# Will this change to a Trainium2 kernel pass its check?

The kernel runs 3 model parts in a row (llama1b, internvit, internlm) on the 8 cores of one Trainium2 chip. It is written with Tile and Bass and kept as a source tree under src/, which a build step joins into one file. The check builds it, runs it in the instruction-level simulator with the race detector on, and compares the outputs with a reference. The source before the change passes.

## The change

~~~diff
--- a/src/orders.py
+++ b/src/orders.py
@@ -7,6 +7,6 @@
 LAYER2 = "r5 Q0 R3 / Q1"
 LAYER2B = """
     [ S0 D0 S1 v0 D1 c40 M0 c41 T0 S2 D2 M1 c42 T1 S3 D3 V0 M2 c43 T2 S4 D4 V1 X0 M3 c44 T3 V2 X1 W0 M4 V3 c45 T4 X2 W1 X3 c46 V4 W2
-    W3 X4 c47 W4 Y0 Y1 e0 r8 r9 N0 r12 P0 c52 c53 U0 c54 c55 ] G0 b1 U1 U2 Z0 y0 U3 Y2 b2 G1 / z0"""
+    W3 X4 c47 W4 Y0 Y1 r8 e0 N0 r9 r12 P0 c52 c53 U0 c54 c55 ] G0 b1 U1 U2 Z0 y0 U3 Y2 b2 G1 / z0"""
 LAST = "G2 G3 G4 K0 K1 K2 Z1 b3 K3 Z2 b4 J0 J1 O0 b5 O1 b6"
 
--- a/src/steps.py
+++ b/src/steps.py
@@ -51,16 +51,16 @@
     elif step == "A0":
         more(e, held, 1, e.at["o2", "got"])
     elif step == "B0":
-        more(e, held, 1, e.at["h0", "got"])
+        more(e, held, 2, e.at["h0", "got"])
         middle.load(e, pid, 1)
     elif step == "B1":
         more(e, held, len(held), e.at["h1", "got"])
     elif step == "W5":
         attention.send(e, 3)
-        e.pool.wait(e.stream.mark["w_up", 2])
+        e.pool.wait(e.stream.mark["w_gate", 4])
         attention.send(e, 4)
         attention.send(e, 5)
-        more(e, held, 4, e.at["o5", "got"])
+        more(e, held, 3, e.at["o5", "got"])
         through = [lane.last() for lane in (e.pe, e.act, e.dve, e.pool)]
         e.stream.join(12, *through)
         e.stream.join(13, *through)
@@ -85,9 +85,16 @@
 }
 TABLES = {"N0": GELU}
 def after_late(e, step):
+    probes = {"W4": ["o24"], "P0": ["h30", "h31a", "h31"], "J1": ["d41"]}
+    def probe():
+        for n in probes.get(step, ()):
+            sem, count = e.at[n, "got"]
+            for c in range(count - 14, count + 1, 2):
+                e.pool.eng.wait_ge(sem, c)
     halves = {"R": f"r{2 * int(step[1:]) + 1}"}.get(step[0], step)
     if halves in SENDS:
         SENDS[halves](e)
+    probe()
     if step in TABLES:
         e.nc.scalar.preload_act_table_set(TABLES[step])
     if step == "N0":
~~~

## Review

The change reorders r8, e0, r9 in LAYER2B, alters two more() counts and a pool wait in W5, and adds pool probes. What do the steps around these lines in src/steps.py do?

~~~text
$ cat -n src/steps.py | sed -n '1,80p'
1	from src.common import consts, rank0, vectors, warm
2	from src.internlm import down as lm_down
3	from src.internlm import fold as lm_fold
4	from src.internlm import front as lm_front
5	from src.internlm import tail as lm_tail
6	from src.internlm import up as lm_up
7	from src.internvit import attention as iv_attention
8	from src.internvit import down as iv_down
9	from src.internvit import fold as iv_fold
10	from src.internvit import front as iv_front
11	from src.internvit import middle as iv_middle
12	from src.internvit import project as iv_project
13	from src.internvit import tail as iv_tail
14	from src.internvit import up as iv_up
15	from src.llama import attention, early, front, hidden, middle, rotary, tail
16	EARLY = {
17	    "N": early.norm, "P": early.spread, "F": front.columns, "f": front.factors, "Q": front.project, "q": front.queries, "y": front.queries_first, "z": front.queries_last, "k": front.keys_values, "R": rotary.products,
18	    "h": rotary.sums, "H": rotary.heads, "S": attention.scores, "D": attention.maxima, "J": attention.maxima_first, "K": attention.maxima_last,
19	    "M": attention.max_rows, "T": attention.weights, "t": attention.mask, "V": attention.values, "X": attention.columns, "W": attention.output,
20	    "A": middle.residual, "C": middle.factors, "E": middle.scale, "B": middle.spread, "G": lambda e, j: hidden.run(e, 0, j), "I": lambda e, j: hidden.run(e, 1, j),
21	    "g": lambda e, j: hidden.gate(e, 0, j), "u": lambda e, j: hidden.up(e, 0, j), "p": lambda e, j: hidden.multiply(e, 0, j), "w": warm.keep,
22	    "a": lambda e, j: hidden.part(e, 0, j, "gate", range(8)), "b": lambda e, j: hidden.part(e, 0, j, "gate", range(8, 16)),
23	    "c": lambda e, j: hidden.part(e, 0, j, "up", range(8)), "d": lambda e, j: hidden.part(e, 0, j, "up", range(8, 16)), "s": lm_fold.run,
24	}
25	LATE = {
26	    "L": tail.left, "a": tail.sum_left, "n": iv_front.norm, "p": iv_front.spread, "R": lambda e, i: (tail.right(e, 2 * i), tail.right(e, 2 * i + 1)), "r": tail.right, "c": tail.right_piece, "Y": tail.sum_right,
27	    "Q": iv_project.run, "v": iv_project.value_rows, "S": iv_attention.scores, "D": iv_attention.maxima, "M": iv_attention.max_rows,
28	    "T": iv_attention.weights, "V": iv_attention.values, "X": iv_attention.columns, "W": iv_attention.output,
29	    "e": iv_middle.early, "N": iv_middle.norm, "P": iv_middle.spread, "U": iv_up.run, "G": iv_down.run, "Z": iv_tail.run,
30	    "b": rank0.part, "w": warm.keep, "s": lm_fold.run, "y": lm_front.norm, "z": lm_front.spread, "K": lm_up.run, "J": lm_down.run, "O": lm_tail.run,
31	}
32	EXP, LN_EXP, GELU = "exp_and_others", "natural_log_exp_and_others", "gelu_apprx_tanh_and_others"
33	def more(e, held, n, *marks):
34	    e.sp.wait(*marks)
35	    e.stream.want(*held[:n])
36	    del held[:n]
37	def after_early(e, step, pid, held):
38	    if step == "k0":
39	        consts.picker(e)
40	    elif step == "F2":
41	        rotary.load(e, 3, 6, e.nc.sync)
42	        vectors.load_biases(e)
43	        vectors.load_gains(e, [n for n in vectors.GAINS if n != "llama1b_g_a"], e.nc.sync)
44	        more(e, held, 1, e.at["hE", "got"])
45	        middle.load(e, pid, 0)
46	        more(e, held, 2)
47	    elif step == "Q2":
48	        consts.bias_rows(e)
49	    elif step == "W0":
50	        vectors.turn_biases(e)
51	    elif step == "A0":
52	        more(e, held, 1, e.at["o2", "got"])
53	    elif step == "B0":
54	        more(e, held, 1, e.at["h0", "got"])
55	        middle.load(e, pid, 1)
56	    elif step == "B1":
57	        more(e, held, len(held), e.at["h1", "got"])
58	    elif step == "W5":
59	        attention.send(e, 3)
60	        e.pool.wait(e.stream.mark["w_up", 2])
61	        attention.send(e, 4)
62	        attention.send(e, 5)
63	        more(e, held, 4, e.at["o5", "got"])
64	        through = [lane.last() for lane in (e.pe, e.act, e.dve, e.pool)]
65	        e.stream.join(12, *through)
66	        e.stream.join(13, *through)
67	    elif step == "I0":
68	        tail.clear(e)
69	        iv_fold.load(e, 0, [e.at["columns", 1]])
70	    elif step == "I3":
71	        iv_fold.run(e, 0)
72	        iv_fold.load(e, 1, [e.at["fold", 0]])
73	    elif step == "s1":
74	        iv_fold.run(e, 1)
75	    elif step == "s3":
76	        lm_fold.release(e, 0)
77	    elif step == "I7":
78	        e.at["hTB free"] = e.pe.last()
79	        e.nc.scalar.preload_act_table_set(LN_EXP)
80	SENDS = {
~~~

The second half of src/steps.py holds after_late, where the change inserts probes. Which sends and table loads follow which step there?

~~~text
$ cat -n src/steps.py | sed -n '81,160p'
81	    "L2": lambda e: tail.send_left(e, 0), "L4": lambda e: tail.send_left(e, 1), "L5": lambda e: tail.send_left(e, 2),
82	    "b0": lambda e: tail.send_right(e, 0, 2), "r7": lambda e: tail.send_right(e, 2, 4), "r9": lambda e: tail.send_right(e, 4, 5),
83	    **{f"W{u}": lambda e, u=u: iv_attention.send(e, u, u + 1) for u in range(5)},
84	    "G0": lambda e: (iv_down.send(e, 0, 1), tail.send_right(e, 5, 7)), "G2": lambda e: iv_down.send(e, 1, 3), "G4": lambda e: iv_down.send(e, 3, 5),
85	}
86	TABLES = {"N0": GELU}
87	def after_late(e, step):
88	    halves = {"R": f"r{2 * int(step[1:]) + 1}"}.get(step[0], step)
89	    if halves in SENDS:
90	        SENDS[halves](e)
91	    if step in TABLES:
92	        e.nc.scalar.preload_act_table_set(TABLES[step])
93	    if step == "N0":
94	        e.exchange.credit("part2 free", [e.arena.h3Tb[:]], [e.at[o, "sent"] for o in ("o20", "o21", "o22", "o23", "o24")])
95	    if step == "L2":
96	        iv_front.ones(e)
97	        iv_fold.biases(e)
98	    elif step == "p1":
99	        lm_fold.release(e, 1, e.at["h21", "got"])
100	    elif step == "Q1":
101	        e.stream.release("w2_qkv", e.at["qkv2", 1])
102	    elif step == "c55":
103	        e.exchange.credit("hid free", [t[:] for t in (e.arena.h4T, e.arena.recv4a, e.arena.recv4b, e.arena.y4)], [e.at["down"]])
104	    elif step == "b2":
105	        lm_down.residual(e)
106	def run_early(e, order, pid, held):
107	    for step in order.split():
108	        EARLY[step[0]](e, int(step[1]))
109	        after_early(e, step, pid, held)
110	def run_late(e, order):
111	    for step in order.split():
112	        if step == "/":
113	            e.leave()
114	            continue
115	        if step in "[]":
116	            e.kept = e.banks.keep(1 if step == "[" else 0)
117	            continue
118	        LATE[step[0]](e, int(step[1:]))
119	        after_late(e, step)
~~~

Which files make up src/, so that the names used by the change can be traced to their definitions?

~~~text
$ wc -l src/*
    1 src/NAME
  206 src/build.py
   15 src/common/arena.py
   27 src/common/banks.py
   17 src/common/config.py
   40 src/common/consts.py
   22 src/common/env.py
   22 src/common/exchange.py
   30 src/common/lanes.py
   25 src/common/matmul.py
   34 src/common/mix.py
    8 src/common/names.py
   43 src/common/norm.py
   95 src/common/places.py
   59 src/common/rank0.py
   35 src/common/rows.py
   35 src/common/sections.py
   11 src/common/shards.py
   70 src/common/softmax.py
   46 src/common/stream.py
   24 src/common/turn.py
   34 src/common/vectors.py
   13 src/common/warm.py
    2 src/internlm/config.py
   29 src/internlm/down.py
   23 src/internlm/fold.py
   24 src/internlm/front.py
   10 src/internlm/plan.py
   14 src/internlm/tail.py
   16 src/internlm/up.py
   21 src/internvit/attention.py
    5 src/internvit/config.py
   18 src/internvit/down.py
   28 src/internvit/fold.py
   20 src/internvit/front.py
   27 src/internvit/middle.py
    9 src/internvit/plan.py
   53 src/internvit/project.py
   16 src/internvit/spread.py
   14 src/internvit/tail.py
   35 src/internvit/up.py
   35 src/llama/attention.py
    4 src/llama/config.py
   32 src/llama/early.py
   65 src/llama/front.py
   26 src/llama/hidden.py
   60 src/llama/middle.py
   17 src/llama/plan.py
   35 src/llama/rotary.py
   69 src/llama/tail.py
    6 src/main.py
   11 src/orders.py
   49 src/schedule.py
  119 src/steps.py
 1804 total
~~~

The listing names stream, exchange, lanes and schedule among its files. In src/steps.py, more() waits on sp and then wants held[:n]. How do want, join, mark and release in src/common/stream.py work?

~~~text
$ cat -n src/common/stream.py | sed -n '1,46p'
1	SHARING = 26
2	class Stream:
3	    def __init__(self, e, tensors, now):
4	        self.e, self.tensors, self.gates = e, tensors, {}
5	        self.queue, self.free, self.slot_of, self.mark, self.n = [], [(s, ()) for s in range(now)], {}, {}, 0
6	        self.touched = set()
7	    def want(self, *loads):
8	        self.queue += loads
9	        self.feed()
10	    def feed(self):
11	        e = self.e
12	        while self.queue and self.free:
13	            key, parts = self.queue.pop(0)
14	            s, marks = self.free.pop(0)
15	            self.n += 1
16	            e.sp.wait(*marks)
17	            if self.n > SHARING or s not in self.gates:
18	                self.gates[s] = e.gate(f"load{self.n:02d}", [self.tensors[s]])
19	            gate = self.gates[s]
20	            how = {} if key[0] == "x" or key in ("w_q", "w_kv", "w_o") else dict(max_dma_last_dim=2048)
21	            for i, (out, src) in enumerate(parts(self.tensors[s])):
22	                if i and key == "w_q":
23	                    gate = e.gate(f"load{self.n:02d}b", [self.tensors[s]])
24	                e.nc.sync.dma_start(out=out, in_=src, **how).then_inc(gate.sem, 16)
25	                self.mark[key] = self.mark[key, i] = gate.raise_by(16)
26	            self.slot_of[key] = s
27	            self.touched.add(s)
28	    def tensor(self, key):
29	        self.touched.add(self.slot_of[key])
30	        return self.tensors[self.slot_of[key]]
31	    def release(self, key, *marks):
32	        self.free.append((self.slot_of[key], marks))
33	        self.feed()
34	    def join(self, slot, *marks):
35	        self.free.append((slot, marks))
36	        self.feed()
37	def view(slot, shape, at=0):
38	    n = 1
39	    for s in shape:
40	        n *= s
41	    names = "abcd"[: len(shape)]
42	    return slot[:, at : at + n].rearrange(f"p ({' '.join(names)}) -> p {' '.join(names)}", **dict(zip(names, shape)))
43	def features(w, k):
44	    return w.rearrange("(p k) n -> p k n", k=k)
45	def blocks(w):
46	    return w.rearrange("(k p) n -> p k n", p=128)
~~~

Stream pairs queued loads with free slots in order, and a feed without either does nothing; mark holds the last gate count under the key. Where does src/schedule.py build held, and in what order do loads stand?

~~~text
$ cat -n src/schedule.py | sed -n '1,49p'
1	from concourse import mybir
2	from src import orders, steps
3	from src.common import consts, rank0, vectors, warm
4	from src.common.env import Env
5	from src.common.names import BF
6	from src.common.sections import section
7	from src.internlm import plan as lm_plan
8	from src.internvit import plan as iv_plan
9	from src.llama import early, plan, rotary
10	def start(e):
11	    loads = [*plan.loads(e.ins), *iv_plan.loads(e.ins), *lm_plan.loads(e.ins)]
12	    e.stream.want(loads[0])
13	    vectors.load_gains(e, ["llama1b_g_a"], e.nc.scalar)
14	    rotary.load(e, 0, 3, e.nc.scalar)
15	    early.load(e)
16	    warm.start(e, 12)
17	    e.nc.scalar.preload_act_table_set(steps.EXP)
18	    consts.fill(e)
19	    consts.fixed(e)
20	    e.sp.wait(e.at["queued"])
21	    e.stream.want(*loads[1 : plan.FIRST])
22	    return loads[plan.FIRST :]
23	def in_flight(*parts):
24	    return [way + part for way in ("got_", "sent_") for part in parts]
25	def run(tc, ins, outs):
26	    e = Env(tc, ins, outs)
27	    nc = tc.nc
28	    e.y = rank0.buffers(nc, BF)
29	    queues = {mybir.EngineType.SP, mybir.EngineType.Activation}
30	    with tc.manual_schedule(engines=queues):
31	        with section(e, "main", ["load31", "load32", "load33", *in_flight("r0", "r2")]):
32	            held = start(e)
33	            pid = nc.sync.partition_id()
34	            steps.run_early(e, orders.ATTENTION1 + " " + orders.HIDDEN, pid, held)
35	            steps.run_late(e, orders.HAND_OVER)
36	            steps.run_late(e, orders.LAYER2)
37	        rank0.store(e, nc.sync, pid, "y0a")
38	        with section(e, "layer2", in_flight("y0c", "h4", "x4")):
39	            steps.run_late(e, orders.LAYER2B)
40	        rank0.store(e, nc.sync, pid, "y0b")
41	        with section(e, "last", [f"got_{p}" for p in ("y1a", "y1b", "y2a", "y2b")], e.pool):
42	            e.dve.mark(nc.vector.memset(e.arena.small2[:, 60:61], 0.0))
43	            steps.run_late(e, orders.LAST)
44	            e.sp.wait(e.at["m3", "got"])
45	        rank0.store(e, nc.sync, pid, "y0c")
46	        rank0.store(e, nc.sync, pid, "y1a")
47	        rank0.store(e, nc.sync, pid, "y1b")
48	        for side in range(2):
49	            rank0.store_side(e, nc.sync, pid, side)
~~~

Nothing printed so far shows the early orders in full. In which order do A0, B0, B1 and W5 stand in src/orders.py, and where do the late steps W4, P0 and J1 fall?

~~~text
$ cat -n src/orders.py | sed -n '1,11p'
1	ATTENTION1 = """
2	    F0 N0 w5 y0 w2 P0 f0 z0 F1 k0 R0 f1 Q1 h0 H0 F2 R1 f2 S0 h1 Q2 D0 H1 R2 M0 S1 D1 T0 t0 Q3 h2 H2 M1 V0 R3 S2 X0 h3 D2 T1 t1 Q4 M2
3	    V1 H3 R4 W0 X1 T2 t2 h4 W1 V2 S3 X2 H4 D3 W2 S4 D4 q5 M3 k5 R5 T3 t3 h5 A0 H5 M4 C0 V3 E0 T4 B0 t4 X3 S5 D5 V4 W3 M5 X4 T5 t5
4	    W4 V5 a0 X5 c0 W5 b0 d0 p0 G1"""
5	HIDDEN = "g2 g3 u2 p2 u3 p3 A1 C1 E1 g4 B1 g5 u4 p4 u5 p5 g6 g7 u6 p6 u7 p7 I0 I1 I2 I3 I4 s0 I5 s1 I6 s2 s3 I7"
6	HAND_OVER = "L1 s4 L2 s5 L3 s6 L4 s7 L5 a0 n0 R0 p0 r2 a1 n1 r3 r4 p1 b0"
7	LAYER2 = "r5 Q0 R3 / Q1"
8	LAYER2B = """
9	    [ S0 D0 S1 v0 D1 c40 M0 c41 T0 S2 D2 M1 c42 T1 S3 D3 V0 M2 c43 T2 S4 D4 V1 X0 M3 c44 T3 V2 X1 W0 M4 V3 c45 T4 X2 W1 X3 c46 V4 W2
10	    W3 X4 c47 W4 Y0 Y1 e0 r8 r9 N0 r12 P0 c52 c53 U0 c54 c55 ] G0 b1 U1 U2 Z0 y0 U3 Y2 b2 G1 / z0"""
11	LAST = "G2 G3 G4 K0 K1 K2 Z1 b3 K3 Z2 b4 J0 J1 O0 b5 O1 b6"
~~~

Nothing printed so far shows how an exchange counts. Which semaphore and count does e.at[name, "got"] carry in src/common/exchange.py?

~~~text
$ cat -n src/common/exchange.py | sed -n '1,22p'
1	from src.common.names import ALL
2	class Exchange:
3	    def __init__(self, e):
4	        self.e, self.first, self.sent = e, True, []
5	    def send(self, name, out, src, tensors, after, repeat=None, rearrange=None, **sizes):
6	        e = self.e
7	        got, sent = e.gate("got_" + name, tensors[:1]), e.gate("sent_" + name, tensors[1:])
8	        e.pool.wait(*after, *self.sent[:-3])
9	        extra = dict(bir_kernel_barrier=ALL) if self.first else {}
10	        self.first = False
11	        kind = dict(repeat=repeat) if repeat else dict(rearrange=rearrange)
12	        e.nc.gpsimd.remote_dma_broadcast_einops(out, src, remote_sem=got.sem, local_sem=sent.sem, sizes=sizes or None, **kind, **extra)
13	        e.at[name, "got"] = got.raise_by(16)
14	        e.at[name, "sent"] = sent.raise_by(e.nc.gpsimd.remote_dma_broadcast_local_sem_inc)
15	        self.sent.append(e.at[name, "sent"])
16	    def credit(self, name, buffers, after):
17	        e = self.e
18	        gate, said = e.gate("credit_" + name, []), e.gate("said_" + name, [])
19	        e.pool.wait(*after)
20	        word = e.nc.gpsimd.remote_sem_update_broadcast(gate.sem, said.sem, replica_group_size=8, release=buffers)
21	        e.at[name] = gate.raise_by(word.ins.remote_sem_inc())
22	        e.at[name, "sent"] = said.raise_by(word.ins.local_sem_inc())
~~~

want takes loads as sp reaches it; sends raise got by 16 and pool waits on earlier sends. Steps T4, B0, t4 stand before W5. Hazards: sp stalls at B0, pool stalls at w_gate 4, probe at partial counts. Which loads does src/llama/plan.py list?

~~~text
$ cat -n src/llama/plan.py | sed -n '1,17p'
1	from src.common.stream import blocks, features, view
2	FIRST = 5
3	def loads(ins):
4	    w = lambda name: ins["llama1b_w_" + name]
5	    x = lambda t: (("x", t), lambda s: [(s[:, 0:2048], ins["llama1b_x"][128 * t : 128 * t + 128, :])])
6	    out = [
7	        x(0),
8	        ("w_q", lambda s: [(view(s, [16, 256])[:, 8 * i : 8 * i + 8], features(w("q")[:, :], 16)[:, 8 * i : 8 * i + 8]) for i in range(2)]),
9	        x(1),
10	        ("w_kv", lambda s: [(view(s, [16, 64], 1024 * i), features(w(c)[:, :], 16)) for i, c in enumerate("kv")]),
11	        x(2),
12	        ("w_o", lambda s: [(view(s, [2, 2048]), blocks(w("o")[:, :]))]),
13	    ]
14	    for c, j in (("gate", 0), ("gate", 2), ("up", 0), ("up", 2), ("gate", 4), ("up", 4), ("gate", 6), ("up", 6)):
15	        out.append((("w_" + c, j), lambda s, c=c, j=j: [(view(s, [16, 256]), features(w(c)[:, 128 * j : 128 * j + 256], 16))]))
16	    down = lambda s, q: [(view(s, [8, 512]), blocks(w("down")[:, 512 * q : 512 * q + 512]))]
17	    return out + [(("w_down", q), lambda s, q=q: down(s, q)) for q in range(4)]
~~~

The plan starts with x0, w_q, x1, w_kv, x2, then holds w_o, gate 0, gate 2, up 0, up 2, gate 4, up 4, gate 6, up 6, four w_down. What slots does src/llama/front.py release or join, and after which marks?

~~~text
$ cat -n src/llama/front.py | sed -n '8,65p'
8	def factors(e, t):
9	    nc, a, act = e.nc, e.arena, e.act
10	    x, ss = e.stream.tensor(("x", t))[:, 0:WIDTH], a.small[:, t : t + 1]
11	    act.wait(e.stream.mark["x", t])
12	    e.at["squared", t] = act.mark(nc.scalar.activation(out=a.junk[:], in_=x, func=AF.Square, scale=WIDTH**-0.5, accum_out=ss))
13	    e.at["rs", t] = inv_rms(e, a.small[:, 8 + t : 9 + t], ss, e.at["squared", t])
14	    release(e, t)
15	def release(e, t):
16	    if ("squared", t) in e.at and ("x turned", t) in e.at:
17	        e.stream.release(("x", t), e.at["x turned", t], e.at["squared", t])
18	def columns(e, t):
19	    a, pe, dve = e.arena, e.pe, e.dve
20	    x, loaded = e.stream.tensor(("x", t))[:, 0:WIDTH], e.stream.mark["x", t]
21	    block, g = x.rearrange("p (f k) -> p k f", k=16), vectors.gain(e, "llama1b_g_a")
22	    for h in range(2):
23	        b = e.banks.next(pe)
24	        pe.wait(loaded, e.at["ident"])
25	        turned = turn(e, b, [block[:, 8 * h + k, :] for k in range(8)])
26	        dve.wait(turned, e.at["llama1b_g_a"], e.at.get(("qkv", t - 2)))
27	        out, ks = a.xT[:, t % 2, 8 * h : 8 * h + 8, :], slice(8 * h, 8 * h + 8)
28	        b.free, e.at["xT", t, h] = scaled(e, out, b.b[:].rearrange("p (k n) -> p k n", n=128), g[:, ks])
29	    e.at["x turned", t] = turned
30	    release(e, t)
31	def project(e, t):
32	    queries(e, t)
33	    keys_values(e, t)
34	def tokens(e, t, k):
35	    if t < DIRECT:
36	        return e.arena.xT[:, t % 2, k, :], e.at["xT", t, k // 8]
37	    return early.turned(e, t, k), e.at["hE", "got"]
38	def queries(e, t, part=slice(0, 16)):
39	    pe, wq = e.pe, view(e.stream.tensor("w_q"), [16, 256])
40	    if part.start == 0:
41	        e.at["q", t] = e.banks.next(pe)
42	    for k in range(16)[part]:
43	        x, ready = tokens(e, t, k)
44	        pe.wait(ready, e.stream.mark["w_q", k // 8])
45	        e.nc.tensor.matmul(out=e.at["q", t].f[:, 0:256], lhsT=x, rhs=wq[:, k, :], start=k == 0, stop=k == 15)
46	def queries_first(e, t):
47	    queries(e, t, slice(0, 8))
48	def queries_last(e, t):
49	    queries(e, t, slice(8, 16))
50	def keys_values(e, t):
51	    nc, a, pe, act = e.nc, e.arena, e.pe, e.act
52	    b, wkv = e.at["q", t], view(e.stream.tensor("w_kv"), [2, 16, 64])
53	    pe.wait(e.stream.mark["w_kv"])
54	    for k in range(16):
55	        ins = nc.tensor.matmul(out=b.f[:, 256:384], lhsT=tokens(e, t, k)[0], rhs=wkv[:, :, k, :], start=k == 0, stop=k == 15)
56	    e.at["qkv", t] = pe.mark(ins)
57	    if t == TILES - 1:
58	        e.stream.release("w_q", e.at["qkv", t])
59	        e.stream.release("w_kv", e.at["qkv", t])
60	        for slot in (10, 11):
61	            e.stream.join(slot, e.at["qkv", t])
62	    act.wait(e.at["qkv", t], e.at.get(("rs", t)), e.at.get(("turned", t - 2)))
63	    rs = a.small[:, 8 + t : 9 + t] if t < DIRECT else 1.0
64	    e.at["qk", t] = act.mark(nc.scalar.activation(out=a.qk[:, t % 2], in_=b.f[:, 0:320], func=AF.Copy, scale=rs))
65	    b.free = e.at["v", t] = act.mark(nc.scalar.activation(out=a.v[:, t, 0, 0:64], in_=b.f[:, 320:384], func=AF.Copy, scale=rs))
~~~

Slots come free for x after x turned and squared, and for w_q, w_kv, 10 and 11 after the last qkv; W5 joins 12 and 13. How many slots start free, and which memory do slots share, in src/common/places.py?

~~~text
$ cat -n src/common/places.py | sed -n '1,80p'
1	from math import prod
2	from src.common.names import BF, F32
3	SLOT, SLOTS = 8192, 12
4	NOW = 10
5	TOP = SLOT * SLOTS
6	LATE = (TOP + 96448, TOP + 104640)
7	PLAN = {
8	    "hE": (SLOT * NOW, [128, 8, 768], BF),
9	    "ident": (TOP, [128, 128], BF),
10	    "mask": (TOP + 256, [128, 128], BF),
11	    "pick": (TOP + 512, [128, 208], BF),
12	    "cols": (TOP + 928, [128, 8], F32),
13	    "gains": (TOP + 960, [128, 80], BF),
14	    "z": (TOP + 1312, [128, 2, 4, 65], BF),
15	    "small": (TOP + 2368, [128, 48], F32),
16	    "eps": (TOP + 2560, [128, 1], F32),
17	    "small2": (TOP + 112832, [128, 64], F32),
18	    "biased": (TOP + 113088, [128, 128], BF),
19	    "bias49": (TOP + 113344, [128, 32], BF),
20	    "half": (TOP + 113408, [128, 1], F32),
21	    "x1": (TOP + 2592, [128, 2048], F32),
22	    "own0": (TOP + 10784, [128, 2048], BF),
23	    "own1": (TOP + 86560, [128, 2048], BF),
24	    "y0": (TOP + 10784, [128, 2048], BF),
25	    "xn": (TOP + 14880, [128, 1024], BF),
26	    "junk": (TOP + 14880, [128, 2048], BF),
27	    "xn2": (TOP + 14880, [128, 1024], BF),
28	    "brow": (TOP + 16928, [33, 1024], BF),
29	    "hs": (TOP + 18976, [128, 2, 16, 48], BF),
30	    "vecrows": (TOP + 18976, [128, 128], BF),
31	    "hs2a": (TOP + 18976, [128, 8, 32], BF),
32	    "hs2b": (TOP + 19488, [128, 8, 48], BF),
33	    "hs3a": (TOP + 20256, [128, 8, 16], BF),
34	    "hs3b": (TOP + 20512, [128, 8, 64], BF),
35	    "hs4": (TOP + 21536, [128, 8, 16], BF),
36	    "blank": (TOP + 22048, [128, 512], BF),
37	    "hTA": (TOP + 22048, [128, 8, 768], BF),
38	    "silu": (TOP + 34336, [128, 2, 384], F32),
39	    "pT": (TOP + 37408, [128, 2, 6, 4, 128], BF),
40	    "xE": (TOP + 49696, [128, 2048], BF),
41	    "xnE": (TOP + 53792, [128, 2048], BF),
42	    "hsE": (TOP + 57888, [128, 48, 16], BF),
43	    "part": (TOP + 49696, [128, 3, 2048], BF),
44	    "recvA": (TOP + 61984, [128, 3, 2048], BF),
45	    "recvB": (TOP + 74272, [128, 3, 2048], BF),
46	    "xT": (TOP + 86560, [128, 2, 16, 128], BF),
47	    "qkT": (TOP + 94752, [128, 5, 768], BF),
48	    "v": (TOP + 102432, [128, 6, 1, 65], BF),
49	    "qk": (TOP + 103232, [128, 2, 5, 64], F32),
50	    "rot_a": (TOP + 105792, [128, 5, 64], F32),
51	    "rot_b": (TOP + 107072, [128, 5, 64], F32),
52	    "turned": (TOP + 108352, [128, 2, 5, 64], BF),
53	    "trig": (TOP + 109632, [128, 3, 6, 32], BF),
54	    "mix": (TOP + 110784, [128, 2, 4, 64], BF),
55	    "mixT": (TOP + 111808, [128, 2, 2, 128], BF),
56	    "hTB": (TOP + 37408, [128, 8, 768], BF),
57	    "hid": (TOP + 49696, [128, 8, 768], BF),
58	    "partL": (TOP + 61984, [128, 5, 1024], BF),
59	    "recvL": (TOP + 72224, [128, 5, 1024], BF),
60	    "recvR": (TOP + 22048, [128, 7, 1024], BF),
61	    "flat": (TOP + 91680, [128, 1024], BF),
62	    "h2Ta": (TOP + 36384, [128, 8, 256], BF),
63	    "h2Tb": (TOP + 40480, [128, 8, 384], BF),
64	    "v2": (TOP + 46624, [128, 5, 2, 65], BF),
65	    "v2T": (TOP + 47936, [128, 640], BF),
66	    "mix2": (TOP + 47936, [128, 2, 2, 64], BF),
67	    "mix2T": (TOP + 48448, [128, 2, 1, 128], BF),
68	    "q2T": (TOP + 82464, [128, 2, 640], BF),
69	    "k2T": (TOP + 85024, [128, 2, 640], BF),
70	    "p2T": (TOP + 66080, [128, 2, 5, 2, 128], BF),
71	    "part2": (TOP + 36384, [128, 5, 1024], BF),
72	    "recv2": (TOP + 72224, [128, 5, 1024], BF),
73	    "wo2": (TOP + 87584, [128, 1024], BF),
74	    "partR": (TOP + 89632, [128, 2, 1024], BF),
75	    "x1b": (TOP + 87584, [128, 1024], F32),
76	    "h3Ta": (TOP + 93728, [128, 8, 128], BF),
77	    "h3Tb": (TOP + 36384, [128, 8, 512], BF),
78	    "hid2": (TOP + 82464, [128, 4, 640], BF),
79	    "recvM": (TOP + 46624, [128, 1, 1024], BF),
80	    "partM": (TOP + 61984, [128, 5, 1024], BF),
~~~

Slots 0 to 9 start free, so w_gate 4 still gets slot 0, which x0 left; no arena row printed up to line 80 but hE lies below TOP. What do e0, N0 and P0 wait on and send?

~~~text
$ cat -n src/internvit/middle.py | sed -n '1,27p'
1	from src.common import rows
2	from src.common.norm import layer_norm
3	from src.internvit import spread as spreading
4	ROWS = slice(0, 112)
5	PIECES = [(u, f"o2{u}") for u in range(5)]
6	COLS = [slice(512 * q, 512 * q + 512) for q in range(2)]
7	def early(e, _=0):
8	    a, banks = e.arena, [e.banks.next(e.pe) for _ in range(2)]
9	    e.pe.wait(e.at["bias row"], e.at["bias rows"], e.at["y0 right", 0])
10	    pieces = lambda q: [(rows.first_row(u + 1), a.recv2[:, u, COLS[q]], e.at[name, "got"]) for u, name in PIECES]
11	    sums = rows.parts(e, *((b, pieces(q), (a.biased, a.y0[:, COLS[q]], False)) for q, b in enumerate(banks)), late=[e.at["o24", "got"]])
12	    next(sums)
13	    e.at["x1b sums"] = banks, sums
14	def norm(e, _=0):
15	    banks, sums = e.at["x1b sums"]
16	    e.at["normed3"] = layer_norm(e, list(zip([b.f[ROWS, :] for b in banks], next(sums))), ROWS, (512, 0), [e.at["turned h21"]])
17	def keep(e):
18	    for q, (b, lane) in enumerate(zip(e.at["x1b sums"][0], (e.dve, e.act))):
19	        lane.wait(e.at["2part", 4, "pe"], e.at["r2", "sent"])
20	        b.free = e.at["x1b", q] = lane.mark(lane.copy(e.arena.x1b[ROWS, COLS[q]], b.f[ROWS, :]))
21	def spread(e, _=0):
22	    a = e.arena
23	    rest = [(32, 48, a.hs3b[:, :, 0:16]), (64, 112, a.hs3b[:, :, 16:64])]
24	    sends = [("h30", slice(0, 8), [(16, 32, a.hs3a[:])], a.h3Ta, a.hs3a, [])]
25	    sends += [(name, slice(4 * i, 4 * i + 4), rest, a.h3Tb, a.hs3b, [e.at["part2 free"]]) for i, name in enumerate(("h31a", "h31"))]
26	    spreading.run(e, sends, ROWS, e.at["normed3"], "internvit_g_m", "internvit_b_m")
27	    keep(e)
~~~

J1 is lm_down.run, and the probe asks for the mark of d41 right after it. Does src/internlm/down.py send d41 within J1, and after which waits?

~~~text
$ cat -n src/internlm/down.py | sed -n '1,29p'
1	from src.common.matmul import HALF
2	from src.common.stream import view
3	from src.internlm.config import ROWS, TOKENS
4	def residual(e):
5	    a = e.arena
6	    src = a.y1[ROWS.stop - 16 : ROWS.stop, :]
7	    e.exchange.send("x4", a.y4[:], src, [a.y4, a.y1], [e.at["y1", 0], e.at["hid free"]], rearrange="R i (S n) -> S (R i) n", S=8)
8	def run(e, side):
9	    a, marks = e.arena, []
10	    part, recv = (a.part4b, a.recv4b) if side else (a.part4a, a.recv4a)
11	    for q, places in ((2 * side, (0, 1)), (2 * side + 1, (2, 3))):
12	        w, banks = view(e.stream.tensor(("w3", "down", q)), [8, 512]), [e.banks.next(e.pe) for _ in places]
13	        e.pe.wait(e.stream.mark["w3", "down", q])
14	        done = []
15	        for half in range(2):
16	            e.pe.wait(e.at["hid3", half])
17	            for n, b in enumerate(banks):
18	                for m in range(2):
19	                    at = 256 * n + 128 * m
20	                    for j in range(4 * half, 4 * half + 4):
21	                        out = b.f[:, TOKENS * m : TOKENS * m + TOKENS]
22	                        ins = e.nc.tensor.matmul(out=out, lhsT=w[:, j, at : at + 128], rhs=a.hid3T[:, j, :], start=m + j == 0, stop=j == 7, skip_group_check=True)
23	                if half:
24	                    done.append(e.pe.mark(ins))
25	        for i, b, ready, lane in zip(places, banks, done, (e.act, e.dve)):
26	            lane.wait(ready, e.at["m3", "sent"])
27	            b.free = lane.mark(lane.copy(part[:, 2 * i : 2 * i + 2, :], b.f[:, 0 : 2 * TOKENS].rearrange("p (m n) -> p m n", m=2), HALF))
28	            marks.append(b.free)
29	    e.exchange.send(f"d4{side}", recv[:], part[:].rearrange("p m n -> p (m n)"), [recv, part], marks, rearrange="R p (S f) -> S p R f", S=8)
~~~

J1 sends d41 itself. The slot hazard was worked through on printed lines; the rule for a partial remote count is not stated there, so that hazard stays open. Does the probe below the full count let the detector report a semaphore race?

## Verdict

1. The change loads w_gate 4 at B0, moves pool's W5 wait to it, reorders r8/e0 and N0/r9, and adds pool waits on partial counts.
2. Loads: schedule.py and stream.py keep the queue order, and ten slots start free (places.py 4). w_gate 4 still follows w_up 2 and takes slot 0, left by x0; its marks (front.py 17) precede B0. It is queued before the o5 wait, so pool's new wait closes no cycle.
3. Probes: o24, h30, h31a, h31 and d41 are sent before their probes, and the part2 credit precedes P0, so a deadlock is unlikely.
4. Weightiest: exchange.py 13 raises got by 16 for a broadcast, likely 2 from each of 8 cores. Before, full-count waits were met only after all arrivals. The probe waits at 2, 4 up to 14, which arrivals from different unordered cores can meet. No line read gives the detector's rule, so this stays open. It likely comes out as a semaphore race.

Forecast: semaphore race.

## The check

~~~text
tile_stack_llama1b_internvit_internlm.py: 52 modules, 1658 lines
E   concourse.bass_interp.WorkerRaceCondition: Worker process crashed during simulation: 1 (exit code 1), 2 (exit code 1), 3 (exit code 1), 4 (exit code 1), 5 (exit code 1), 7 (exit code 1), 8 (exit code 1)
E   Worker 1 raised bass_rust.SemaphoreRace: core 3 (I-6277) increments semaphore 196:got_o24 from 2 to 4 and is ordered neither after Pool (I-6284)'s wait for it >= 2 nor after core 0 (I-6277) (incremented it to 2), which that wait counted: on hardware it may land first and be what that wait saw instead.
E   (The other workers' errors are in this exception's `raised`, and on stderr.)
1 failed
~~~

## Finding the cause

The check answered the last question: the detector reports a semaphore race on got_o24, for Pool's wait at 2. The full wait at 16 takes all arrivals together. With the partial counts taken out of the probe, does the kernel pass with the new orders and loads?

The message names semaphore 196, got_o24: core 3's increment from 2 to 4 is ordered neither after Pool's wait for it >= 2 (I-6284) nor after core 0's increment to 2. exchange.py line 13 raises the expected got count by 16 for one broadcast, and the two increments named each add 2. The new probe() in after_late of src/steps.py, called after W4 sends o24, loops with range(count - 14, count + 1, 2), so Pool first waits for 2. The added range line set it off. Waits at the mark's own count need every arrival of that send, so no other arrival can stand in.

~~~diff
--- a/src/steps.py
+++ b/src/steps.py
@@ -89,8 +89,7 @@
     def probe():
         for n in probes.get(step, ()):
             sem, count = e.at[n, "got"]
-            for c in range(count - 14, count + 1, 2):
-                e.pool.eng.wait_ge(sem, c)
+            e.pool.eng.wait_ge(sem, count)
     halves = {"R": f"r{2 * int(step[1:]) + 1}"}.get(step[0], step)
     if halves in SENDS:
         SENDS[halves](e)
~~~

The semaphore race on got_o24 should be gone, and the probes for h30, h31a, h31 and d41 should raise none either, as they too wait for full counts. The kernel likely passes; a hazard in the changed orders that the early stop hid is possible.

~~~text
tile_stack_llama1b_internvit_internlm.py: 52 modules, 1657 lines
Relative error of output 0 in the simulator: 4.125e-03
Relative error of output 1 in the simulator: 5.474e-03
Relative error of output 2 in the simulator: 6.657e-03
1 passed
~~~

## Why

The probe added to after_late in src/steps.py made Pool wait on the semaphore got_o24 at 2, 4 and so on up to the full count; src/common/exchange.py raises that count by 16 for one send. The first run stopped with a SemaphoreRace: core 3's increment from 2 to 4 was ordered neither after Pool's wait for 2 nor after core 0's increment to 2, which that wait had counted. The second run kept the new loads, W5 wait and step order, changed the probe alone to one full-count wait per name, and passed. The partial waits on the other four names were never reported, so the runs do not show whether they fail too. In these runs, Pool's wait for part of got_o24's count failed where the increments of two cores were unordered, while waits for its full count held.

Read before the verdict: src/steps.py:1-80, src/steps.py:81-160, src/common/stream.py:1-46, src/schedule.py:1-49, src/orders.py:1-11, src/common/exchange.py:1-22, src/llama/plan.py:1-17, src/llama/front.py:8-65, src/common/places.py:1-80, src/internvit/middle.py:1-27, src/internlm/down.py:1-29.
